# Will this change to a Trainium2 kernel pass its check?

The kernel runs 3 model parts in a row (starcoder3, gmlpb, pe) on the 8 cores of one Trainium2 chip. It is written with Tile and Bass and kept as a source tree under src/, which a build step joins into one file. The check builds it, runs it in the instruction-level simulator with the race detector on, and compares the outputs with a reference. The source before the change passes.

## The change

~~~diff
--- a/src/gmlp/order.py
+++ b/src/gmlp/order.py
@@ -31,7 +31,6 @@
             down.send(s, 0, 4, 1, after=s.m["gate"])
         else:
             eplan.load(s, ("w_k", "w_q", "w_v"), [s.m["gate"]])
-            down.load(s, 4, k=slice(0, 3))
         gate.seed(s, b, s.banks.ring(0), x, ready)
         if b == 0:
             fill(s, 3)
--- a/src/pe/order.py
+++ b/src/pe/order.py
@@ -14,7 +14,7 @@
     enter.own_columns(s, s.pid["pool"])
     down.settle(s)
     down.send(s, 2, after=s.m["all1", 0])
-    down.load(s, 4, [s.m["all1", 0]], slice(3, 6))
+    down.load(s, 4, [s.m["all1", 0]])
     plan.load(s, ("w_o", "w_up"), ())
     plan.store_y1(s)
     down.load(s, 5)
--- a/src/star/down.py
+++ b/src/star/down.py
@@ -13,9 +13,8 @@
     s.got += [region(s, x, at).take(f"got{j}", [128, TILES, 512]) for j, x, at in ((1, "B", 0), (2, "B", 6144), (3, "D", 24576), (4, "B", 12288), (5, "D", 14336))]
     s.y0 = region(s, "C").take("y0", [80, D])
     s.all0 = [s.nc.dram_tensor(f"all0_{j}", [640, 512], s.y0.dtype) for j in range(6)]
-def load(s, j, after=(), k=slice(0, 6)):
-    mark = s.stream.load(s.wd[j][:, k], rows(s.ins[N + "w_down"])[:, k, 512 * j : 512 * j + 512], after)
-    s.m.setdefault(("wd", j), []).append(mark)
+def load(s, j, after=()):
+    s.m["wd", j] = s.stream.load(s.wd[j], rows(s.ins[N + "w_down"])[:, :, 512 * j : 512 * j + 512], after)
 def load_bias(s):
     s.m["bd"] = s.stream.load(s.bd, s.ins[N + "b_down"].partition_broadcast(128))
 def add_bias(s, t):
--- a/src/star/norm2.py
+++ b/src/star/norm2.py
@@ -34,6 +34,8 @@
     for m in range(3):
         mark = s.dve.mark(s.dve.e.tensor_scalar(s.hown[t][:, m], half(ps)[:, m * 128 : (m + 1) * 128], col(s, N + "g_m", m), col(s, N + "b_m", m), ALU.mult, ALU.add))
     ring.give(b, mark)
-    s.m["h2", t] = s.exchange.gather(f"h{t}", s.h2[:, t], s.hown[t], "R p h t -> S p R h t", [mark])
+    s.m["hown", t] = mark
+def send(s, t, after=None):
+    s.m["h2", t] = s.exchange.gather(f"h{t}", s.h2[:, t], s.hown[t], "R p h t -> S p R h t", [s.m["hown", t], after])
     s.m["h_read"] = [*s.m.get("h_read", []), s.exchange.read]
 
--- a/src/star/order.py
+++ b/src/star/order.py
@@ -124,7 +124,11 @@
             next(s.attention, None)
             if t in (2, 3) and third == 1:
                 norm2.turn(s, t - 2, s.flip_ring)
+                if t == 3:
+                    norm2.send(s, 1)
         norm2.send_stats(s, t)
+        if t == 2:
+            norm2.send(s, 0, s.m["mixall", 4])
         if t in (1, 2):
             norm2.normalise(s, t - 1)
             down.add_bias(s, t - 1)
@@ -138,6 +142,7 @@
         if m % 2:
             t = 2 + m // 2
             norm2.turn(s, t, s.flip_ring)
+            norm2.send(s, t, s.m["h2", 2] if t > 2 else None)
             down.add_bias(s, t)
             if t < 4:
                 norm2.normalise(s, t + 1)
~~~

## Review

The change moves the norm2 gather out of turn into a new send and merges the two w_down column loads of slice 4 into one. This listing is to find out which files src/ holds, so that the path of the exchange is known.

~~~text
$ wc -l src/*
    1 src/NAME
  206 src/build.py
   33 src/common/arena.py
   21 src/common/banks.py
   41 src/common/clock.py
   27 src/common/consts.py
   63 src/common/exchange.py
   24 src/common/fold.py
    7 src/common/kit.py
   57 src/common/norm.py
   14 src/common/plan.py
   41 src/common/rope.py
   44 src/common/softmax.py
   22 src/common/state.py
   20 src/common/stream.py
   34 src/common/vectors.py
    8 src/common/warm.py
    3 src/gmlp/config.py
   85 src/gmlp/enter.py
   69 src/gmlp/gate.py
   47 src/gmlp/order.py
   48 src/gmlp/plan.py
   17 src/gmlp/pos.py
   16 src/main.py
   36 src/pe/attend.py
    5 src/pe/config.py
   44 src/pe/enter.py
   67 src/pe/mlp.py
   95 src/pe/order.py
   59 src/pe/out.py
   58 src/pe/plan.py
   40 src/pe/qkv.py
   70 src/schedule.py
   62 src/star/attend.py
    7 src/star/config.py
   75 src/star/down.py
   99 src/star/first.py
   38 src/star/norm2.py
  198 src/star/order.py
   39 src/star/out.py
   98 src/star/qkv.py
   29 src/star/up.py
 2067 total
~~~

The listing gave the files, among them src/common/exchange.py with 63 lines and src/star/order.py with 198. This read is to find out how gather orders its writes and what exchange.read stands for.

~~~text
$ cat -n src/common/exchange.py | sed -n '1,63p'
1	from concourse.replica_groups import CoreAddress, get_dma_mask_from_physical, logical_to_physical_core_id
2	from src.common.clock import Count
3	LANES = 12
4	ROOT_TOTAL = 96
5	class Exchange:
6	    def __init__(self, tc, pool):
7	        self.tc, self.pool, self.n = tc, pool, 0
8	        self.lanes = [Count(tc, f"sent{i}") for i in range(LANES)]
9	        self.last = [None] * LANES
10	    def _lane(self):
11	        i = self.n % LANES
12	        self.n += 1
13	        self.pool.wait(self.last[i])
14	        return i, self.lanes[i]
15	    def _send(self, name, out, in_, after, sizes, **form):
16	        arrived = Count(self.tc, "x_" + name)
17	        i, lane = self._lane()
18	        self.pool.wait(*after)
19	        self.pool.e.remote_dma_broadcast_einops(out, in_, arrived.sem, lane.sem, sizes=sizes or None, **form)
20	        self.last[i] = self.read = lane.expect(self.pool.e.remote_dma_broadcast_local_sem_inc)
21	        return arrived.expect(16)
22	    def signal(self, name, after=()):
23	        arrived = Count(self.tc, "x_" + name)
24	        i, lane = self._lane()
25	        self.pool.wait(*after)
26	        ins = self.pool.e.remote_sem_update_broadcast(arrived.sem, lane.sem).ins
27	        self.last[i] = lane.expect(ins.local_sem_inc())
28	        return arrived.expect(ins.remote_sem_inc())
29	    def gather(self, name, out, in_, pattern, after=(), **sizes):
30	        return self._send(name, out, in_, after, sizes, repeat=pattern)
31	    def scatter(self, name, out, in_, pattern, after=(), **sizes):
32	        return self._send(name, out, in_, after, sizes, rearrange=pattern)
33	    def to_root(self, name, parts_of, after=()):
34	        n = len(parts_of(0))
35	        return self._direct(name, lambda rank: [(0, out, in_) for out, in_ in parts_of(rank)], 16 * n, ROOT_TOTAL * n, after, True)
36	    def to_group(self, name, parts_of, after=()):
37	        near = lambda rank: [(4 * (rank // 4) + r, out, in_) for out, in_ in parts_of(rank) for r in range(4)]
38	        n = 16 * len(near(0))
39	        return self._direct(name, near, n, n, after, False)
40	    def _direct(self, name, sends_of, most, total, after, to_root):
41	        arrived = Count(self.tc, "x_" + name)
42	        i, lane = self._lane()
43	        local, arrivals = {}, [0] * 8
44	        for arm in self.pool.e.switch_core_id():
45	            for count, n in after:
46	                self.pool.e.wait_ge(count.sem, n)
47	            rank, base = arm.logical % 8, arm.logical - arm.logical % 8
48	            engines = 0
49	            for to, out, in_ in sends_of(rank):
50	                phys = logical_to_physical_core_id(base + to, arm.node_id_4)
51	                peer, mask = CoreAddress.from_physical(phys), get_dma_mask_from_physical(arm.pa.phys, phys)
52	                self.pool.e.remote_dma(out, in_, arrived.sem, lane.sem, peer.pnc, peer.rid, mask)
53	                engines += mask.bit_count()
54	                if rank not in local:
55	                    arrivals[to] += mask.bit_count()
56	            local[rank] = engines
57	            if engines < most:
58	                self.pool.e.nop().then_inc(lane.sem, most - engines)
59	            if to_root and rank:
60	                self.pool.e.nop().then_inc(arrived.sem, total)
61	        assert all(a == total or not a for a in arrivals), arrivals
62	        self.last[i] = self.read = lane.expect(most)
63	        return arrived.expect(total)
~~~

The diff shows src/star/order.py as the file with the changed loop over t. This read is to find out where mixall, h2 and the stats gathers are issued relative to the new norm2.send lines.

~~~text
$ cat -n src/star/order.py | sed -n '70,149p'
70	        qkv.rotate(s, 0, j, s.turn_ring)
71	    accs = B(0, 1)
72	    s.score_ring, s.flip_ring, s.mix_ring = B(2, 3, 4), B(5, 6), B(7)
73	    qkv.send_kv(s, 1, *next(qkv.block(s, 1, None, accs)), accs)
74	    for part in qkv.block(s, 1, 0, accs):
75	        pass
76	    qkv.evacuate(s, 1, 0, *part, accs)
77	    qkv.rotate(s, 1, 0, s.flip_ring)
78	    s.sp.wait(s.m["kv_all", 1])
79	    down.load_bias(s)
80	    up.load(s, 20, 24)
81	    gplan.load_win(s, 0, 1, (0,))
82	    qkv.receive_kv(s, 0)
83	    qkv.rotate(s, 0, None, s.flip_ring)
84	    qkv.turn_v(s, (0, 1, 2), s.flip_ring)
85	    units = _units(s)
86	    for j in (1, 2):
87	        for part in qkv.block(s, 1, j, accs):
88	            next(units)
89	        qkv.evacuate(s, 1, j, *part, accs)
90	        warm.keep(s, 3, accs.ids[accs.n % 2])
91	        qkv.rotate(s, 1, j, s.flip_ring)
92	    qkv.receive_kv(s, 1)
93	    qkv.rotate(s, 1, None, s.flip_ring)
94	    qkv.turn_v(s, (3, 4), s.flip_ring)
95	    s.attention = units
96	def _small_loads(s):
97	    raw = Count(s.tc, "tables_raw")
98	    for t, n in ((s.ga, "g_a"), (s.ba, "b_a")):
99	        raw.add(s.act.e.dma_start(out=t, in_=s.ins[N + n].rearrange("(p k) -> p k", p=128)), 16)
100	    for t, n in zip(s.raw_tables, ("cos", "sin")):
101	        s.m["tables_raw"] = raw.add(s.act.e.dma_start(out=t, in_=s.ins[N + n].rearrange("(p t) w -> p t w", p=128)), 16)
102	def _units(s):
103	    for u in range(18):
104	        if u < 15:
105	            attend.scores(s, u, s.score_ring)
106	            attend.start(s, u, s.score_ring)
107	        if u >= 3 and u % 3 == 2:
108	            attend.product(s, (u - 5) // 3, s.mix_ring)
109	            attend.send(s, (u - 5) // 3)
110	        if 1 <= u < 16:
111	            attend.finish(s, u - 1)
112	        if 2 <= u < 17:
113	            attend.turn(s, u - 2, s.flip_ring)
114	        yield
115	def back(s):
116	    B = s.banks.ring
117	    wo = B(0, 1)
118	    for _ in range(5):
119	        next(s.attention)
120	        warm.keep(s, 2, 1)
121	    for t in range(5):
122	        out.add_bias(s, t)
123	        for third, _ in enumerate(out.tile(s, t, wo)):
124	            next(s.attention, None)
125	            if t in (2, 3) and third == 1:
126	                norm2.turn(s, t - 2, s.flip_ring)
127	        norm2.send_stats(s, t)
128	        if t in (1, 2):
129	            norm2.normalise(s, t - 1)
130	            down.add_bias(s, t - 1)
131	    s.preload(ACT.Gelu_apprx_tanh)
132	    s.m["attention_over"] = [(s.pe, s.pe.n), (s.dve, s.dve.n), (s.act, s.act.n), (s.pool, s.pool.n), *s.m["mix_read"]]
133	    ring = B(2, 3, 4)
134	    s.down_ring = B(5, 6, 7)
135	    norm2.normalise(s, 2)
136	    for m in range(6):
137	        _whole(s, up.block(s, 0, m, ring))
138	        if m % 2:
139	            t = 2 + m // 2
140	            norm2.turn(s, t, s.flip_ring)
141	            down.add_bias(s, t)
142	            if t < 4:
143	                norm2.normalise(s, t + 1)
144	    down.send_residual(s)
145	    for m in range(6):
146	        _whole(s, up.block(s, 1, m, ring))
147	        if m == 0:
148	            up0_over = [(s.pe, s.pe.n)]
149	    s.sp.wait(s.m["h2", 4], *s.m["attention_over"], *(s.m["acc", 1, j] for j in range(3)), s.m["vT", 1], s.m["kv_read", 1])
~~~

The listing gave src/star/norm2.py with 38 lines, whose turn function loses its gather. This read is to find out which tiles h2 and hown are, and who writes and reads them.

~~~text
$ cat -n src/star/norm2.py | sed -n '1,38p'
1	from src.common import norm
2	from src.common.banks import half
3	from src.common.clock import Ring
4	from src.common.kit import F32, ALU
5	from src.common.plan import region
6	from src.common.vectors import col
7	from src.star.config import N, TILES, D
8	def place(s):
9	    t = region(s, "G", 2304, 2304 + 2560)
10	    s.norm_st = t.take("norm_st", [128, TILES, 2], F32)
11	    s.norm_got = [t.take(f"norm_got{i}", [128, 8, 2], F32) for i in range(TILES)]
12	    s.norm_c = [t.take(f"norm_c{i}", [128, 7], F32) for i in range(TILES)]
13	    s.hn = Ring([t.take(f"hn{i}", [128, 384]) for i in range(2)])
14	    s.hown = [s.g.take(f"hown{i}", [128, 3, 128]) for i in range(TILES)]
15	    s.h2 = region(s, "D").take("h2", [128, TILES, 8, 3, 128])
16	def send_stats(s, t):
17	    s.m["stats", t] = s.exchange.gather(f"st{t}", s.norm_got[t], s.norm_st[:, t], "R p t -> S p R t", [s.m["x2", t]])
18	def normalise(s, t):
19	    dve, c = s.dve, s.norm_c[t]
20	    norm.finish1(s, s.norm_got[t], c, D, s.m["stats", t])
21	    slot, hn = s.hn.take(dve)
22	    mark = dve.mark(dve.e.tensor_scalar(hn, s.x2[:, t], c[:, 0:1], c[:, 3:4], ALU.subtract, ALU.mult))
23	    s.m["hn", t] = (slot, hn, mark)
24	def turn(s, t, ring):
25	    pe = s.pe
26	    slot, hn, mark = s.m["hn", t]
27	    b, ps = ring.take(pe)
28	    pe.wait(mark)
29	    for m in range(3):
30	        last = pe.e.transpose(half(ps)[:, m * 128 : (m + 1) * 128], hn[:, m * 128 : (m + 1) * 128], s.c["ident"])
31	    done = pe.mark(last)
32	    s.hn.give(slot, done)
33	    s.dve.wait(done)
34	    for m in range(3):
35	        mark = s.dve.mark(s.dve.e.tensor_scalar(s.hown[t][:, m], half(ps)[:, m * 128 : (m + 1) * 128], col(s, N + "g_m", m), col(s, N + "b_m", m), ALU.mult, ALU.add))
36	    ring.give(b, mark)
37	    s.m["h2", t] = s.exchange.gather(f"h{t}", s.h2[:, t], s.hown[t], "R p h t -> S p R h t", [mark])
38	    s.m["h_read"] = [*s.m.get("h_read", []), s.exchange.read]
~~~

The listing gave src/star/down.py with 75 lines, where load now stores one mark in place of a list. This read is to find out how the mark at key wd is consumed and whether a consumer still expects a list.

~~~text
$ cat -n src/star/down.py | sed -n '1,75p'
1	from src.common.fold import fold
2	from src.common.kit import ALU, rows
3	from src.common.plan import region
4	from src.star.config import N, CHUNKS, TILES, D
5	SLOTS = 3
6	def place(s):
7	    b = region(s, "B")
8	    s.wd = [b.take(f"wd{j}", [128, 6, 512]) for j in range(6)]
9	    s.bd = region(s, "E", 24576).take("bd", [128, 384])
10	    s.part = [region(s, "C").take("part0", [128, TILES, 512])]
11	    s.part += [region(s, "A", 5120 * (j % SLOTS)).take(f"part{j}", [128, TILES, 512]) for j in range(1, 6)]
12	    s.got = [region(s, "G", s.xown_byte + 4096).take("got0", [128, TILES, 512])]
13	    s.got += [region(s, x, at).take(f"got{j}", [128, TILES, 512]) for j, x, at in ((1, "B", 0), (2, "B", 6144), (3, "D", 24576), (4, "B", 12288), (5, "D", 14336))]
14	    s.y0 = region(s, "C").take("y0", [80, D])
15	    s.all0 = [s.nc.dram_tensor(f"all0_{j}", [640, 512], s.y0.dtype) for j in range(6)]
16	def load(s, j, after=(), k=slice(0, 6)):
17	    mark = s.stream.load(s.wd[j][:, k], rows(s.ins[N + "w_down"])[:, k, 512 * j : 512 * j + 512], after)
18	    s.m.setdefault(("wd", j), []).append(mark)
19	def load_bias(s):
20	    s.m["bd"] = s.stream.load(s.bd, s.ins[N + "b_down"].partition_broadcast(128))
21	def add_bias(s, t):
22	    s.dve.wait(s.m["bd"], s.m["x2", t], s.m["hn", t][2])
23	    s.m["x2b", t] = s.dve.mark(s.dve.e.tensor_tensor(s.x2[:, t], s.x2[:, t], s.bd, ALU.add))
24	def send_residual(s):
25	    s.m["x2s"] = s.exchange.scatter("x2", s.x2s, s.x2, "R (S p) i f -> S (i p) R f", [*(s.m["x2b", t] for t in range(TILES)), s.m["h2", 4]])
26	    s.m["residual_sent"] = s.exchange.read
27	def partial(s, j, t, ring, clock):
28	    pe = s.pe
29	    c = next(i for i, (f, n) in enumerate(CHUNKS) if f <= t < f + n)
30	    b, ps = ring.take(pe)
31	    pe.wait(s.m["hid", c], s.m["wd", j])
32	    for k in range(6):
33	        if k:
34	            yield
35	        last = pe.e.matmul(ps, lhsT=s.hid[:, k, t * 128 : (t + 1) * 128], rhs=s.wd[j][:, k], start=k == 0, stop=k == 5)
36	    done = pe.mark(last)
37	    def empty():
38	        over = (s.m["attention_over"], s.m["part_sent", j - SLOTS] if j > SLOTS else None)
39	        clock.wait(done, *over)
40	        out = s.part[j][:, t]
41	        mark = clock.mark(clock.e.copy(out, ps) if clock is s.act else clock.e.tensor_copy(out, ps))
42	        ring.give(b, mark)
43	        s.m["partial", j, t] = mark
44	    s.unsettled = empty
45	    yield
46	def settle(s):
47	    empty, s.unsettled = s.unsettled, None
48	    if empty:
49	        empty()
50	def send(s, j, t0=0, n=TILES, after=None):
51	    marks = [s.m["partial", j, t] for t in range(t0, t0 + n)]
52	    if (j, t0) == (0, 0):
53	        marks.append(s.exchange.signal("free", [s.m["residual_sent"], *s.m["h_read"]]))
54	    tiles = slice(t0, t0 + n)
55	    mark = s.exchange.scatter(f"dn{j}_{t0}", s.got[j][:, tiles], s.part[j][:, tiles], "R (S p) i f -> S (R p) i f", [*marks, after])
56	    s.m.setdefault(("got", j), []).append(mark)
57	    s.m.setdefault(("part_sent", j), []).append(s.exchange.read)
58	def own(s, j, tiles, ring, clock, stats=None):
59	    js, first, rows = slice(j * 512, (j + 1) * 512), 16 * tiles[0], 16 * (tiles[-1] + 1)
60	    res = s.x2s.rearrange("p R f -> p (R f)")[:rows, js]
61	    b, ps, mark = fold(s, s.got[j], tiles, rows, s.m["got", j], ring, res if clock is s.act else None, s.m["x2s"])
62	    clock.wait(stats(ps, mark) if stats else mark, *s.m["part_sent", 0])
63	    out, src = s.y0[first:rows, js], ps[first:rows]
64	    if clock is s.act:
65	        ins = clock.e.copy(out, src)
66	    else:
67	        clock.wait(s.m["x2s"])
68	        ins = clock.e.tensor_tensor(out, src, res[first:], ALU.add)
69	    done = clock.mark(ins)
70	    ring.give(b, done)
71	    s.m["folded", j, tiles[0]] = mark
72	    s.m["y0", j] = [*s.m.get(("y0", j), []), done]
73	def send_rows(s, j, after=()):
74	    out = s.all0[j][:, :].rearrange("(i s p) f -> s i p f", s=8, p=16)
75	    s.m["all0", j] = s.exchange.to_root(f"y0_{j}", lambda rank: [(out[rank], s.y0[:, j * 512 : (j + 1) * 512])], [*s.m["y0", j], *after])
~~~

Those lines showed that partial waits on the wd mark. The earlier lines showed that gather waits its list on pool, and that every gather takes one of LANES lanes in turn; they left open where mixall is set. This read of src/star/attend.py is to find out when attend.send for tile 4 is issued and what its gather waits for on pool.

~~~text
$ cat -n src/star/attend.py | sed -n '1,62p'
1	from src.common import softmax
2	from src.common.clock import Ring
3	from src.common.plan import region
4	from src.star.config import TILES
5	UNITS = [(t, h) for t in range(TILES) for h in range(3)]
6	def place(s):
7	    f = region(s, "F")
8	    s.soft = softmax.rings(f, "sm", 512)
9	    s.pT = Ring([f.take(f"pT{i}", [128, 4, 3, 128]) for i in range(2)])
10	    s.mix = [f.take(f"mix{t}", [128, 3, 128]) for t in range(TILES)]
11	    d = region(s, "D")
12	    s.mixall = [d.take(f"mixall{t}", [128, 8, 3, 128]) for t in range(TILES)]
13	    s.m["mix_read"] = []
14	def span(t):
15	    first = 0 if t < 4 else 1
16	    return first, t + 1 - first
17	def scores(s, u, ring):
18	    t, h = UNITS[u]
19	    r0, nb = span(t)
20	    n, pe = nb * 128, s.pe
21	    b, ps = ring.take(pe)
22	    need = [s.m["qk", p, j] for p in range(1 if t < 3 else 2) for j in (None, h)]
23	    pe.wait(*need, s.m["diag"], s.m["edge"], s.m["ident"])
24	    pe.e.matmul(ps[:, :n], lhsT=s.q[:, h, t * 128 : (t + 1) * 128], rhs=s.k[:, r0 * 128 : r0 * 128 + n], start=True, stop=False)
25	    if t >= 3:
26	        pe.e.matmul(ps[:, :128], lhsT=s.c["ident"], rhs=s.c["edge"], start=False, stop=False)
27	    last = pe.e.matmul(ps[:, n - 128 : n], lhsT=s.c["ident"], rhs=s.c["diag"], start=False, stop=True)
28	    s.m["s", u] = (b, ps, n, pe.mark(last))
29	def start(s, u, ring):
30	    b, ps, n, mark = s.m["s", u]
31	    if u == 0:
32	        for e in (s.dve, s.act):
33	            e.wait(s.m["rows_gone"])
34	    s.m["started", u] = softmax.start(s, b, ps, n, mark, ring, s.soft)
35	def finish(s, u):
36	    s.m["p", u] = softmax.finish(s, s.m["started", u], s.soft)
37	def turn(s, u, ring):
38	    t, h = UNITS[u]
39	    clock = s.act
40	    if h == 0:
41	        s.pT_now, s.m["pT"] = s.pT.open(), []
42	    i, pT, credit = s.pT_now
43	    clock.wait(*credit)
44	    nb = span(t)[1]
45	    s.m["pT"].append(softmax.turn(s, *s.m["p", u], nb, pT[:, :nb, h], ring, clock, s.soft))
46	def product(s, t, ring):
47	    r0, nb = span(t)
48	    pe = s.pe
49	    slot, pT, _ = s.pT_now
50	    b, ps = ring.take(pe)
51	    pe.wait(*s.m["pT"], *(s.m["v", r0 + k] for k in range(nb)))
52	    for k in range(nb):
53	        last = pe.e.matmul(ps[:, :384], lhsT=s.v[:, r0 + k], rhs=pT[:, k], start=k == 0, stop=k == nb - 1)
54	    done = pe.mark(last)
55	    s.pT.give(slot, done)
56	    s.dve.wait(done)
57	    mark = s.dve.mark(s.dve.e.tensor_copy(s.mix[t], ps[:, :384].rearrange("p (h t) -> p h t", h=3)))
58	    ring.give(b, mark)
59	    s.m["mix", t] = mark
60	def send(s, t):
61	    s.m["mixall", t] = s.exchange.gather(f"mix{t}", s.mixall[t], s.mix[t], "R p h t -> S p R h t", [s.m["mix", t], s.m["h_free"]])
62	    s.m["mix_read"].append(s.exchange.read)
~~~

The earlier lines left open what out.tile does per third. This read of src/star/out.py is to find out how many yields it gives per tile and which mixall marks it waits for.

~~~text
$ cat -n src/star/out.py | sed -n '1,39p'
1	from concourse import bass
2	from src.common.kit import ALU, ACT, rows
3	from src.common.plan import region
4	from src.star.config import N, TILES
5	def place(s):
6	    c, g = region(s, "C"), s.g
7	    s.wo = c.take("wo", [128, 24, 384])
8	    s.xown_byte = g.at_ - g.first
9	    s.xown = g.take("xown", [128, TILES, 384])
10	    s.x2 = g.take("x2", [128, TILES, 384])
11	    tail = region(s, "F", 24 * 1024)
12	    s.bo = tail.take("bo", [128, 384])
13	    s.junk = tail.take("junk", [128, 384])
14	def load(s):
15	    pid = s.pid["sp"] = s.nc.sync.partition_id()
16	    st, x = s.stream, s.ins[N + "x"].rearrange("(t p) n -> p t n", p=128)
17	    s.m["xown"] = st.load(s.xown, x[:, :, bass.ds(pid * 384, 384)])
18	    s.m["bo"] = st.load(s.bo, s.ins[N + "b_o"].partition_broadcast(128))
19	    s.m["wo"] = st.slices(s.wo, rows(s.ins[N + "w_o"]), 12)
20	def add_bias(s, t):
21	    s.dve.wait(s.m["xown"], s.m["bo"])
22	    s.m["xown", t] = s.dve.mark(s.dve.e.tensor_tensor(s.xown[:, t], s.xown[:, t], s.bo, ALU.add))
23	def tile(s, t, ring):
24	    pe, dve, act = s.pe, s.dve, s.act
25	    b, ps = ring.take(pe)
26	    pe.wait(s.m["mixall", t])
27	    for k in range(24):
28	        pe.wait(s.m["wo"][k])
29	        last = pe.e.matmul(ps[:, :384], lhsT=s.mixall[t][:, k // 3, k % 3], rhs=s.wo[:, k], start=k == 0, stop=k == 23)
30	        if k % 8 == 7 and k < 23:
31	            yield
32	    done = pe.mark(last)
33	    st = s.norm_st[:, t]
34	    dve.wait(done, s.m["xown", t])
35	    x2 = dve.mark(dve.e.scalar_tensor_tensor(s.x2[:, t], ps[:, :384], 1.0, s.xown[:, t], ALU.mult, ALU.add, accum_out=st[:, 0:1]))
36	    ring.give(b, x2)
37	    act.wait(x2, s.m.get(("x2", t - 1)))
38	    s.m["x2", t] = act.mark(act.e.activation(s.junk, s.x2[:, t], ACT.Square, accum_out=st[:, 1:2]))
39	    yield
~~~

Those lines showed that out.tile yields three times; the earlier lines showed that attend.send for tile 4 belongs to unit 17. This read of src/star/qkv.py is to find out how often block yields, so whether unit 17 has run before norm2.send of tile 0.

~~~text
$ cat -n src/star/qkv.py | sed -n '1,80p'
1	from src.common import rope
2	from src.common.banks import half
3	from src.common.clock import Ring
4	from src.common.kit import ALU, ACT
5	from src.common.plan import region
6	from src.common.vectors import col
7	from src.star.config import N, SCALE, T, PASSES
8	def place(s):
9	    g = s.g
10	    s.q, s.k, s.vT, s.v = (g.take(n, sh) for n, sh in (("q", [128, 3, T]), ("k", [128, T]), ("vT", [128, T]), ("v", [128, 5, 128])))
11	    at = g.at_ - g.first
12	    s.rope_s = Ring([g.take(f"rope_s{i}", [128, 384]) for i in range(4)])
13	    s.rope_a, s.rope_b = (Ring([g.take(f"rope_{n}{i}", [128, 384]) for i in range(2)]) for n in "ab")
14	    s.x2s = region(s, "G", at).take("x2s", [80, 8, 384])
15	    c = region(s, "B", 18432)
16	    s.wkv_own = c.take("wkv_own", [128, 24, 64])
17	    s.kv_own = [c.take(f"kv_own{p}", [64, n]) for p, (_, n) in enumerate(PASSES)]
18	    s.kv_all = [c.take(f"kv_all{p}", [128, 2, n]) for p, (_, n) in enumerate(PASSES)]
19	def own_weights(s):
20	    s.dve.wait(*s.m["wkv"])
21	    for i, w in enumerate((s.wk, s.wv)):
22	        s.m["wkv_own"] = s.dve.mark(s.dve.e.tensor_copy(s.wkv_own[:, :, 32 * i : 32 * i + 32], w))
23	def _kv(s, p, k, ps):
24	    n = PASSES[p][1] // 2
25	    for h in range(2):
26	        last = s.pe.e.matmul(ps[64 * h : 64 * h + 64, :n], lhsT=s.wkv_own[:, k], rhs=s.hT[p][:, k, h * n : (h + 1) * n], start=k == 0, stop=k == 23)
27	    return last
28	def chunk(s, p, k, accs):
29	    pe = s.pe
30	    pe.wait(s.m["h", p][k], s.m["wq"][k])
31	    n = PASSES[p][1]
32	    for j in range(3):
33	        last = pe.e.matmul(accs[j][1][:, :n], lhsT=s.wq[:, k, j * 128 : (j + 1) * 128], rhs=s.hT[p][:, k], start=k == 0, stop=k == 23)
34	        if k == 23:
35	            s.m["acc", p, j] = pe.mark(last)
36	def block(s, p, j, ring):
37	    pe = s.pe
38	    n = PASSES[p][1]
39	    i, ps = ring.take(pe)
40	    pe.wait(s.m["wkv_own"])
41	    for k in range(24):
42	        pe.wait(s.m["h", p][k])
43	        if j is None:
44	            last = _kv(s, p, k, ps)
45	        else:
46	            last = pe.e.matmul(ps[:, :n], lhsT=s.wq[:, k, j * 128 : (j + 1) * 128], rhs=s.hT[p][:, k], start=k == 0, stop=k == 23)
47	        if j is not None and k % 8 == 7 and k < 23:
48	            yield
49	    s.m[("kv", p) if j is None else ("acc", p, j)] = pe.mark(last)
50	    yield i, ps
51	def send_kv(s, p, i, ps, ring):
52	    n = PASSES[p][1] // 2
53	    s.dve.wait(s.m["kv", p])
54	    for h in range(2):
55	        mark = s.dve.mark(s.dve.e.tensor_copy(s.kv_own[p][:, h * n : (h + 1) * n], ps[64 * h : 64 * h + 64, :n]))
56	    ring.give(i, mark)
57	    def parts_of(rank):
58	        to = slice(32 * (rank % 4), 32 * (rank % 4) + 32)
59	        return [(s.kv_all[p][to, v], s.kv_own[p][32 * v : 32 * v + 32, :]) for v in range(2)]
60	    s.m["kv_all", p] = s.exchange.to_group(f"kv{p}", parts_of, [mark])
61	    s.m["kv_read", p] = s.exchange.read
62	def receive_kv(s, p):
63	    act, (t0, n) = s.act, PASSES[p]
64	    act.wait(s.m["kv_all", p], s.m["vec"])
65	    slot, k = s.rope_s.take(act)
66	    mark = act.mark(act.e.activation(k[:, :n], s.kv_all[p][:, 0], ACT.Identity, bias=col(s, N + "b_k"), scale=1.0))
67	    s.m["raw_qk", p, None] = (slot, k, mark)
68	    s.m["vT", p] = act.mark(act.e.activation(s.vT[:, t0 : t0 + n], s.kv_all[p][:, 1], ACT.Identity, bias=col(s, N + "b_v"), scale=1.0))
69	def evacuate(s, p, j, i, ps, ring):
70	    n, act = PASSES[p][1], s.act
71	    act.wait(s.m["acc", p, j], s.m["vec"])
72	    slot, q = s.rope_s.take(act)
73	    mark = act.mark(act.e.activation(q[:, :n], ps[:, :n], ACT.Identity, bias=s.bq_scaled[:, j : j + 1], scale=SCALE))
74	    ring.give(i, mark)
75	    s.m["raw_qk", p, j] = (slot, q, mark)
76	def rotate(s, p, j, ring):
77	    slot, q, mark = s.m["raw_qk", p, j]
78	    t0, n = PASSES[p]
79	    out = s.k[:, t0 : t0 + n] if j is None else s.q[:, j, t0 : t0 + n]
80	    turned = rope.apply(s, s.c["rot_half"], s.m["rot_half"], q[:, :n], mark, s.cos[:, t0 : t0 + n], s.sin[:, t0 : t0 + n], s.m["tables"], out, ring, [s.rope_a, s.rope_b])
~~~

Those lines showed that qkv.block yields three times for j in (1, 2), so six units run in front, five in back and three per tile: unit 17 falls in tile 2, third 0, ahead of norm2.send of tile 0. The earlier lines showed the first part of back in src/star/order.py. This read is to find out what follows line 149 and which loads and sends come after the h2 gathers there.

~~~text
$ cat -n src/star/order.py | sed -n '144,198p'
144	    down.send_residual(s)
145	    for m in range(6):
146	        _whole(s, up.block(s, 1, m, ring))
147	        if m == 0:
148	            up0_over = [(s.pe, s.pe.n)]
149	    s.sp.wait(s.m["h2", 4], *s.m["attention_over"], *(s.m["acc", 1, j] for j in range(3)), s.m["vT", 1], s.m["kv_read", 1])
150	    down.load(s, 0)
151	    gplan.load_wpos0(s, up0_over)
152	    gplan.load_wout(s, 0, 0)
153	    gplan.load_gains(s, 0)
154	    gplan.load_wout(s, 0, 1)
155	    gplan.load_win(s, 0, 1, (2,))
156	    gplan.load_rows(s, [(s.pe, s.pe.n)])
157	    gplan.load_win(s, 0, 0)
158	    down.load(s, 1)
159	    eplan.load_early(s, [(s.act, s.act.n)])
160	    gplan.load_win(s, 1, 1, (0,))
161	    gplan.load_gains(s, 1)
162	    for m in range(6):
163	        _whole(s, up.block(s, 2, m, ring))
164	        if m == 1:
165	            for t in range(3):
166	                _whole(s, down.partial(s, 0, t, s.down_ring, (s.dve, s.act)[t % 2]))
167	            down.send(s, 0, 0, 3)
168	    up2_over = [(s.pe, s.pe.n)]
169	    s.bulk = _bulk(s)
170	    fill(s, 24)
171	    down.settle(s)
172	    _whole(s, down.partial(s, 0, 3, s.down_ring, s.dve))
173	    down.send(s, 0, 3, 1)
174	    fill(s, 4)
175	    pos.turn(s, 0, B(1, 2))
176	    fill(s, 5)
177	    s.sp.wait(*up2_over, *s.m["got", 0])
178	    gplan.load_win(s, 1, 1, (2,))
179	    down.load(s, 2)
180	    gplan.load_wpos1(s)
181	    gplan.load_bias1(s)
182	    down.own(s, 0, range(4), s.down_ring, s.act, lambda ps, mark: enter.stats_in(s, ps, mark))
183	def _whole(s, steps):
184	    for _ in steps:
185	        pass
186	    down.settle(s)
187	def _bulk(s):
188	    for m in range(6):
189	        down.settle(s)
190	        yield from up.block(s, 3, m, s.down_ring)
191	    s.m["wu_over"] = (s.pe, s.pe.n)
192	    for j, t in [(0, 4)] + [(j, t) for j in range(1, 6) for t in range(5)]:
193	        down.settle(s)
194	        yield from down.partial(s, j, t, s.down_ring, s.act)
195	def fill(s, n):
196	    down.settle(s)
197	    for _ in range(n):
198	        next(s.bulk, None)
~~~

This read of src/star/up.py is to find out how many steps up.block has in bulk, to place the first partial of slice 4.

~~~text
$ cat -n src/star/up.py | sed -n '1,29p'
1	from src.common.kit import ACT, rows
2	from src.common.plan import region
3	from src.common.vectors import col
4	from src.star.config import N, CHUNKS, T
5	def place(s):
6	    s.wu = region(s, "A").take("wu", [128, 24, 768])
7	    q = region(s, "G", s.q_byte)
8	    s.hid = q.take("hid", [128, 6, T])
9	def load(s, first, last):
10	    w = rows(s.ins[N + "w_up"])
11	    s.m["wu"] = [*s.m.get("wu", []), *s.stream.slices(s.wu[:, first:last], w[:, first:last], 4)]
12	def block(s, c, m, ring):
13	    f, n = CHUNKS[c]
14	    t0, w = f * 128, n * 128
15	    pe, act = s.pe, s.act
16	    b, ps = ring.take(pe)
17	    pe.wait(*(s.m["h2", t] for t in range(f, f + n)))
18	    for k in range(24):
19	        if k and k % 4 == 0:
20	            yield
21	        pe.wait(s.m["wu"][k])
22	        last = pe.e.matmul(ps[:, :w], lhsT=s.wu[:, k, m * 128 : (m + 1) * 128], rhs=s.h2[:, f : f + n, k // 3, k % 3], start=k == 0, stop=k == 23)
23	    done = pe.mark(last)
24	    def empty():
25	        act.wait(done)
26	        s.m["hid", c] = act.mark(act.e.activation(s.hid[:, m, t0 : t0 + w], ps[:, :w], ACT.Gelu_apprx_tanh, bias=col(s, N + "b_up", m), scale=1.0))
27	        ring.give(b, s.m["hid", c])
28	    s.unsettled = empty
29	    yield
~~~

Work called by normalise can stand behind the new pool waits. This read of src/common/norm.py is to find out what a pool instruction there waits for and who waits for it.

~~~text
$ cat -n src/common/norm.py | sed -n '1,40p'
1	from src.common.kit import I32, ALU, AX, EPS
2	SEED, C0, C1 = float(0x5F1FFFF9), 1.68191391, 0.703952253
3	def root(s, v, y, ready):
4	    s.dve.wait(ready)
5	    s.pool.wait(s.dve.mark(s.dve.e.tensor_scalar(v, v, EPS, None, ALU.add)), s.m["half"])
6	    half = s.half[v.base_partition() : v.base_partition() + v.shape[0], : v.shape[1]]
7	    return s.pool.mark(s.pool.e.tensor_tensor(y, v, half, ALU.pow))
8	def rsqrt1(s, v, y, t, w):
9	    d = s.dve
10	    chain = lambda ins: d.wait(d.mark(ins))
11	    d.e.tensor_scalar(w[:, 0:1], v, -C1, -C1 * EPS, ALU.mult, ALU.add)
12	    d.e.tensor_scalar(w[:, 1:2], v, -0.5, -0.5 * EPS, ALU.mult, ALU.add)
13	    chain(d.e.tensor_scalar(v, v, EPS, None, ALU.add))
14	    chain(d.e.tensor_scalar(t.bitcast(I32), v.bitcast(I32), 1, None, ALU.logical_shift_right))
15	    chain(d.e.tensor_scalar(y.bitcast(I32), t.bitcast(I32), -1.0, SEED, ALU.mult, ALU.add))
16	    for i, c0 in enumerate((C0, 1.5)):
17	        chain(d.e.tensor_scalar(t, y, w[:, i : i + 1], y, ALU.mult, ALU.mult))
18	        chain(d.e.scalar_tensor_tensor(y, t, c0, y, ALU.add, ALU.mult))
19	def finish1(s, got, c, width, arrived):
20	    d = s.dve
21	    d.wait(arrived)
22	    chain = lambda ins: d.wait(d.mark(ins))
23	    chain(d.e.tensor_reduce(c[:, 0:2], got.rearrange("p R t -> p t R"), AX.X, ALU.add))
24	    chain(d.e.tensor_scalar(c[:, 0:2], c[:, 0:2], 1.0 / width, None, ALU.mult))
25	    chain(d.e.scalar_tensor_tensor(c[:, 2:3], c[:, 0:1], c[:, 0:1], c[:, 1:2], ALU.mult, ALU.subtract))
26	    chain(d.e.tensor_scalar(c[:, 2:3], c[:, 2:3], -1.0, 0.0, ALU.mult, ALU.max))
27	    rsqrt1(s, c[:, 2:3], c[:, 3:4], c[:, 4:5], c[:, 5:7])
28	def finish(s, got, tot, small, n, width, arrived):
29	    d = s.dve
30	    d.wait(arrived)
31	    d.wait(d.mark(d.e.tensor_reduce(tot, got.rearrange("p R i t -> p i t R"), AX.X, ALU.add)))
32	    d.wait(d.mark(d.e.tensor_scalar(tot, tot, 1.0 / width, None, ALU.mult)))
33	    var, y, t = (small[:, i, :n] for i in range(3))
34	    d.wait(d.mark(d.e.tensor_tensor(t, tot[:, :, 0], tot[:, :, 0], ALU.mult)))
35	    d.wait(d.mark(d.e.tensor_tensor(var, tot[:, :, 1], t, ALU.subtract)))
36	    d.wait(root(s, var, y, d.mark(d.e.tensor_scalar(var, var, 0.0, None, ALU.max))))
37	def spread(s, vals, hilo, rows, out, rings):
38	    dve, pe, act, tiles = s.dve, s.pe, s.act, vals.shape[1]
39	    dve.wait(dve.mark(dve.e.tensor_copy(hilo[:, :, :, 0], vals)))
40	    split = dve.mark(dve.e.tensor_tensor(hilo[:, :, :, 1], vals, hilo[:, :, :, 0], ALU.subtract))
~~~

Those lines showed that norm.finish1 stays on dve while root uses pool. This search over src/ is to find every line that advances the bulk steps, so the count ahead of partial of slice 4 is complete.

~~~text
$ grep -rnE 'fill\(s|s\.bulk|down\.partial|_whole\(' src
src/pe/order.py:13:    fill(s, 18)
src/pe/order.py:28:    fill(s, 2)
src/pe/order.py:38:    fill(s, 4)
src/pe/order.py:44:                fill(s, 3)
src/pe/order.py:55:            fill(s, (2, 4, 2)[u - 6])
src/pe/order.py:61:    fill(s, 6)
src/pe/order.py:69:    fill(s, 8)
src/pe/order.py:74:    fill(s, 4)
src/pe/order.py:77:    fill(s, 99)
src/common/consts.py:3:def fill(s, t, value, *cuts):
src/common/consts.py:15:    s.m["ident"] = fill(s, t["ident"], 0.0, (eq, 1.0, 0, [[-1, 128]], 1))
src/common/consts.py:16:    s.m["ones"] = fill(s, t["ones"], 1.0)
src/common/consts.py:17:    s.m["rot_half"] = fill(s, t["rot_half"], 0.0, (eq, -1.0, -64, [[-1, 128]], 1), (eq, 1.0, 64, [[-1, 128]], 1))
src/common/consts.py:18:    s.m["diag"] = fill(s, t["diag"], 0.0, (ge, HIDDEN, 0, [[-1, 128]], 1))
src/common/consts.py:19:    s.m["edge"] = fill(s, t["edge"], 0.0, (gt, HIDDEN, 0, [[1, 128]], -1))
src/gmlp/order.py:12:        fill(s, 9)
src/gmlp/order.py:20:        fill(s, 2)
src/gmlp/order.py:24:        fill(s, 19)
src/gmlp/order.py:37:            fill(s, 3)
src/gmlp/order.py:39:            fill(s, 4)
src/gmlp/order.py:41:            fill(s, 12)
src/star/order.py:137:        _whole(s, up.block(s, 0, m, ring))
src/star/order.py:146:        _whole(s, up.block(s, 1, m, ring))
src/star/order.py:163:        _whole(s, up.block(s, 2, m, ring))
src/star/order.py:166:                _whole(s, down.partial(s, 0, t, s.down_ring, (s.dve, s.act)[t % 2]))
src/star/order.py:169:    s.bulk = _bulk(s)
src/star/order.py:170:    fill(s, 24)
src/star/order.py:172:    _whole(s, down.partial(s, 0, 3, s.down_ring, s.dve))
src/star/order.py:174:    fill(s, 4)
src/star/order.py:176:    fill(s, 5)
src/star/order.py:183:def _whole(s, steps):
src/star/order.py:194:        yield from down.partial(s, j, t, s.down_ring, s.act)
src/star/order.py:195:def fill(s, n):
src/star/order.py:198:        next(s.bulk, None)
~~~

The search showed the complete list of fill calls: 33 steps in src/star/order.py, 37 and 42 in src/gmlp/order.py, and 18 in src/pe/order.py ahead of line 17, 130 together. Slice 4 begins after 36 + 6 + 3 * 30 = 132 steps. The open question is whether the check on the changed kernel agrees.

## Verdict

1. The change sends h2 tile 0 after the stats of tile 2 and after mixall 4, sends tiles 3 and 4 after h2 2, and loads wd4 whole after all1 0.
2. Overwrite: h2 tile t lies on mixall t (both from D, 6144 bytes a tile). Before and now, normalise waits for stats t, which every core sends after x2 t, so after its PE read mixall t; send waits on the hown mark that follows.
3. Missing mark or deadlock: block yields 3 times, so 6 units run in front, 5 in back, 3 per tile. Unit 17, which sends mix 4, is the 18th: tile 2, third 0. Thus each core's mix 4 gather stands on pool ahead of the new wait. Each h2 2 gather likewise precedes the wait for it. finish1 runs on dve without pool.
4. Counts: the swap of two gathers only exchanges lanes; a lane is reused after its last mark. h_read still holds five reads.
5. wd4: the lower half, B 24576 to 27648, overlaps kv_all1, guarded by the sp wait on vT 1 at line 149. The upper half keeps its place. The later load loses no wait.
6. Partial 4 starts after 132 bulk steps; 130 precede line 17, so its mark exists.
7. The heaviest risk, a pool cycle across cores, comes out closed.

Forecast: passes.

## The check

~~~text
tile_stack_starcoder3_gmlpb_pe.py: 40 modules, 1907 lines
Relative error of output 0 in the simulator: 5.431e-03
Relative error of output 1 in the simulator: 8.131e-03
Relative error of output 2 in the simulator: 9.059e-03
1 passed
~~~

## What the pass rests on

The check passed, as the verdict expected. The list in norm2.send holds the hown mark and the optional after, and the hown mark also carries the stats order. This search in lib/concourse is to find out where a read of unwritten bytes is reported.

~~~text
$ grep -rnE 'uninitialized|potentially conflicting|class RaceCondition|RaceCondition\(' lib/concourse
(library or docs, not printed)
~~~

This search in docs/ is to find out where a page speaks of the race detector and of unwritten bytes.

~~~text
$ grep -rnE 'uninitiali|unwritten|race detector|RaceCondition' docs
(library or docs, not printed)
~~~

The search in lib/concourse pointed to bass_interp_rust.pyi lines 453 and 1131, where a switch for the check of unwritten reads stands on by default. This run is to find out whether the hown mark in norm2.send is what makes the moved gathers safe, and with which report its loss ends.

The mark at key hown orders the gather on pool behind the DVE write of hown and, since that write follows normalise and so the stats of all cores, behind the reads of mixall by every core's PE. Without it the gather of tile 1 goes out straight after that of tile 0, and the gather of tile 2 once pool reaches it. Neither mixall 4 nor h2 2 replaces that order, so the transfer can take hown bytes that DVE has not yet written.

~~~diff
--- a/src/star/norm2.py
+++ b/src/star/norm2.py
@@ -36,6 +36,6 @@
     ring.give(b, mark)
     s.m["hown", t] = mark
 def send(s, t, after=None):
-    s.m["h2", t] = s.exchange.gather(f"h{t}", s.h2[:, t], s.hown[t], "R p h t -> S p R h t", [s.m["hown", t], after])
+    s.m["h2", t] = s.exchange.gather(f"h{t}", s.h2[:, t], s.hown[t], "R p h t -> S p R h t", [after])
     s.m["h_read"] = [*s.m.get("h_read", []), s.exchange.read]
 
~~~

The build should succeed; the run should stop with a bad read, an uninitialized read of a hown tile by a gather on pool, likely hown1. A data race report between DVE and that transfer is the less likely outcome.

~~~text
tile_stack_starcoder3_gmlpb_pe.py: 40 modules, 1907 lines
E   concourse.bass_interp.WorkerRaceCondition: Worker process crashed during simulation: 2 (exit code 1), 3 (exit code 1), 4 (exit code 1), 5 (exit code 1), 6 (exit code 1)
E   Worker 2 raised bass_rust.RaceCondition: Single-core race (core 1)
E   READ(timed_kernel/hown1_147) without proper synchronization with prior op WRITE(timed_kernel/hown1_147) which is DVE instruction #194, but this READ is only synchronized with DVE instructions through #177.
E   Prior Instruction I-11968 : DVE TensorScalarPtr wait:S[pe]>=86 out=[dt.bfloat16@timed_kernel/hown1_147_set:[[384, 128], [1, 128]]] in=[dt.bfloat16@bank6_set:[[1024, 128], [1, 128]], dt.float32@timed_kernel/vec_cols_105_set+5:[[128, 128], [1, 1]], dt.float32@timed_kernel/vec_cols_105_set+8:[[128, 128], [1, 1]]] op0=AluOpType.mult reverse0=False op1=AluOpType.add reverse1=False apply_transpose=False is_tensor_scalar_addr=False is_scalar_tensor_tensor=False is_tensor_tensor_scan=False negate_second_output=False  update:S[dve]++1 layer=timed_kernel
E   Current Instruction I-11972 :  PL RemoteDMABroadcastHostgenTriggerAnt wait:S[sent0]>=128 out=[dt.bfloat16@timed_kernel/h2_151_set+3072:[[15360, 128], [1, 3072]]] in=[dt.bfloat16@timed_kernel/hown1_147_set:[[384, 128], [1, 384]]] contiguous_bytes=768 remote_sem=142 remote_sem_name=x_h1 local_sem_update=SyncUpdate(sync_type='semaphore', id=116, ant_name='sent0', update_mode='sem-add-imm', update_value=16, update_reg=None) src_stride_d=0 src_stride_i=262144 src_stride_j=0 dst_stride_s=768 dst_stride_i=262144 dst_stride_j=0 dim_i=128 dim_j=1 dst_shared=False cce=0 cce_dtype=0 replica_group_size=8 port_peer_only=False  layer=timed_kernel
E   Prior WRITE AP: PhysicalAccessPattern(ap=[[384, 128], [1, 128]], offset=0, dtype=dt.bfloat16, dynamic_ap_info=None, memref='timed_kernel/hown1_147', memsetref='timed_kernel/hown1_147_set', shape_register=None, bass_ap=None)
E   Current READ AP: PhysicalAccessPattern(ap=[[384, 128], [1, 384]], offset=0, dtype=dt.bfloat16, dynamic_ap_info=None, memref='timed_kernel/hown1_147', memsetref='timed_kernel/hown1_147_set', shape_register=None, bass_ap=None)
E   Shadow view of prior WRITE:1035
E   Shadow view of current READ:1046
E   Prior Instruction Traceback:
E     File "test_sim_stack_starcoder3_gmlpb_pe.py", line 1161, in test_tile_stack_starcoder3_gmlpb_pe
E       _rtest()
E     File "test_sim_stack_starcoder3_gmlpb_pe.py", line 867, in test_tile_stack_starcoder3_gmlpb_pe
E       _ret = tile_stack_starcoder3_gmlpb_pe_kernel(tc, ins, outs)
E     File "src/main.py:16, in tile_stack_starcoder3_gmlpb_pe_kernel
E       schedule__run(tc, {k: whole(v) for k, v in ins.items()}, [whole(o) for o in outs])
E     File "src/schedule.py:22, in schedule__run
E       star_order__back(s)
E     File "src/star/order.py:126, in star_order__back
E       star_norm2__turn(s, t - 2, s.flip_ring)
E     File "src/star/norm2.py:35, in star_norm2__turn
E       mark = s.dve.mark(s.dve.e.tensor_scalar(s.hown[t][:, m], common_banks__half(ps)[:, m * 128 : (m + 1) * 128], common_vectors__col(s, star_config__N + "g_m", m), common_vectors__col(s, star_config__N + "b_m", m), common_kit__ALU.mult, common_kit__ALU.add))
E   Current Instruction Traceback:
E     File "test_sim_stack_starcoder3_gmlpb_pe.py", line 1161, in test_tile_stack_starcoder3_gmlpb_pe
E       _rtest()
E     File "test_sim_stack_starcoder3_gmlpb_pe.py", line 867, in test_tile_stack_starcoder3_gmlpb_pe
E       _ret = tile_stack_starcoder3_gmlpb_pe_kernel(tc, ins, outs)
E     File "src/main.py:16, in tile_stack_starcoder3_gmlpb_pe_kernel
E       schedule__run(tc, {k: whole(v) for k, v in ins.items()}, [whole(o) for o in outs])
E     File "src/schedule.py:22, in schedule__run
E       star_order__back(s)
E     File "src/star/order.py:128, in star_order__back
E       star_norm2__send(s, 1)
E     File "src/star/norm2.py:39, in star_norm2__send
E       s.m["h2", t] = s.exchange.gather(f"h{t}", s.h2[:, t], s.hown[t], "R p h t -> S p R h t", [after])
E     File "src/common/exchange.py:30, in gather
E       return self._send(name, out, in_, after, sizes, repeat=pattern)
E     File "src/common/exchange.py:19, in _send
E       self.pool.e.remote_dma_broadcast_einops(out, in_, arrived.sem, lane.sem, sizes=sizes or None, **form)
E     File "concourse/bass.py", line 830, in remote_dma_broadcast_einops
E   caused by RuntimeError: in instruction I-11972: OpDebugInfo(OpDebugInfoData { op_name: None, tensorizer_id: None, filename: Some("tile_stack_starcoder3_gmlpb_pe.py"), lineno: Some(143), bass_funcname: Some("common_exchange__Exchange._send"), kernel_name: Some("test_tile_stack_starcoder3_gmlpb_pe:timed_kernel"), 
E   (The other workers' errors are in this exception's `raised`, and on stderr.)
1 failed
~~~

## Why

In src/star/norm2.py, send passes the mark s.m["hown", t] to the gather of h2. That mark comes from the last of the three DVE writes of hown in turn, so the pool waits for them before the gather. With the mark the check passed; without it, worker 2 raised RaceCondition: the pool's read of hown1 was synchronized with DVE only through #177, while a DVE write of hown1 was #194. The runs do not isolate the waits on mixall 4 and h2 2, or the merged wd4 load.

The try's forecast slipped in expecting an uninitialized read; the printed report was a data race on hown1.

In the source before the change and in the version that passed, each gather of hown waited for the mark of that tile's last DVE write; the version without that wait failed.

Read before the verdict: src/common/exchange.py:1-63, src/star/order.py:70-149, src/star/norm2.py:1-38, src/star/down.py:1-75, src/star/attend.py:1-62, src/star/out.py:1-39, src/star/qkv.py:1-80, src/star/order.py:144-198, src/star/up.py:1-29, src/common/norm.py:1-40.
